# Will this change to a Trainium2 kernel pass its check?

The kernel runs 3 model parts in a row (tinyllama, hgrn, minicpm2) on the 8 cores of one Trainium2 chip. It is written with Tile and Bass and kept as a source tree under src/, which a build step joins into one file. The check builds it, runs it in the instruction-level simulator with the race detector on, and compares the outputs with a reference. The source before the change passes.

## The change

~~~diff
--- a/src/common/boxes.py
+++ b/src/common/boxes.py
@@ -1,17 +1,23 @@
 from src.common.arena import Buf
-from src.common.chunks import COUNT, WIDTH
+from src.common.chunks import COUNT, HALF, HALVES, WIDTH
 from src.common.types import BF16, CORES, F32, P
+HID_TILES = 8
 PLAN = [
     *[Buf(f"box{c}{i}", (P, CORES * 2 * WIDTH), BF16, "start", "end") for c in range(COUNT) for i in range(2)],
     *[Buf(f"row_box{c}{i}", (CORES, WIDTH), F32, "start", "end") for c in range(COUNT) for i in range(2)],
+    *[Buf(f"y_box{i}", (HALF, CORES, 2 * P), BF16, "start", "end") for i in range(HALVES)],
+    Buf("hid_box", (P, CORES * HID_TILES * WIDTH), BF16, "start", "end"),
 ]
 class Boxes:
     def __init__(self, arena):
         self.wide = [[arena.take(f"box{c}{i}") for i in range(2)] for c in range(COUNT)]
         self.rows = [[arena.take(f"row_box{c}{i}") for i in range(2)] for c in range(COUNT)]
+        self.y = [arena.take(f"y_box{i}") for i in range(HALVES)]
+        self.hid = arena.take("hid_box")
         self.turn, self.row_turn = [0] * COUNT, [0] * COUNT
     def all(self):
-        return [box[:] for kind in (self.wide, self.rows) for pair in kind for box in pair]
+        pairs = [box for kind in (self.wide, self.rows) for pair in kind for box in pair]
+        return [box[:] for box in (*pairs, *self.y, self.hid)]
     def next(self, c, width=WIDTH, parts=2):
         box = self.wide[c][self.turn[c] % 2]
         self.turn[c] += 1
@@ -20,4 +26,7 @@
         box = self.rows[c][self.row_turn[c] % 2]
         self.row_turn[c] += 1
         return box[:]
+    def hidden(self, first, tiles):
+        lo, n = first * CORES * WIDTH, tiles * CORES * WIDTH
+        return self.hid[:, lo : lo + n].rearrange("p (r i t) -> p r i t", r=CORES, i=tiles)
 
--- a/src/common/exchange.py
+++ b/src/common/exchange.py
@@ -1,8 +1,8 @@
+from src.common.stream import SYNC
 from src.common.types import CORES
 CHIP = [list(range(CORES))]
-MOVES = 32
+MOVES = 48
 SPREAD = "R p j t -> S p R j t"
-DEAL = "R p S j t -> S p R j t"
 ROWS = "R p t -> S (R p) t"
 class Line:
     def __init__(self, tc, boxes):
@@ -10,19 +10,10 @@
         with tc.collective(replica_groups=CHIP, shared_outs=boxes, sems=MOVES, stream="line") as self.cc:
             self.cc.wait_entry_barrier(synchronizes=boxes)
             self.free = list(self.cc.sems)
-    def gather(self, dst, src, pattern=SPREAD):
-        self._move(dst, src, repeat=pattern)
-    def scatter(self, dst, src, pattern=DEAL):
-        self._move(dst, src, rearrange=pattern)
-    def _move(self, dst, src, **form):
+    def gather(self, dst, src, pattern=SPREAD, after=None):
         sem = self.free.pop(0)
-        inc = self.cc.remote_dma_broadcast_einops(dst, src, remote_sem=sem, **form)
-        self.cc.wait_inc(sem, inc, acquire=[dst])
-class Side:
-    def __init__(self, tc):
-        self.tc = tc
-    def gather(self, dst, src, pattern):
-        with self.tc.collective(replica_groups=CHIP, shared_outs=[dst], sems=1, stream="side") as cc:
-            inc = cc.remote_dma_broadcast_einops(dst, src, remote_sem=cc.sems[0], repeat=pattern)
-            cc.wait_inc(cc.sems[0], inc, acquire=[dst])
+        inc = self.cc.remote_dma_broadcast_einops(dst, src, remote_sem=sem, repeat=pattern)
+        if after is not None:
+            self.tc.add_manual_dep(self.cc.last_trigger.ins, after.ins.name, SYNC, reason="the receivers' buffer is free by then")
+        self.last = self.cc.wait_inc(sem, inc, acquire=[dst])
 
--- a/src/common/glu.py
+++ b/src/common/glu.py
@@ -2,8 +2,9 @@
 from src.common.matmul import accumulate
 from src.common.types import ACT, P
 class GateUp:
-    def __init__(self, kit, feed, weights, tiles, factors, hid):
+    def __init__(self, kit, feed, weights, tiles, factors, hid, box):
         self.kit, self.feed, self.weights, self.tiles, self.factors, self.hid = kit, feed, weights, tiles, factors, hid
+        self.box, self.hold = box, None
     def steps(self):
         return [lambda i=i: self.tile(i) for i in range(len(self.tiles))]
     def wave_steps(self, parts):
@@ -39,18 +40,25 @@
         nc.vector.tensor_mul(both[0:m], ps[0:m], self.factors.out[0:m].unsqueeze(1).to_broadcast([m, 2, t]))
         nc.scalar.activation(act[0:m], both[0:m, 0, :], ACT.Silu)
         nc.vector.tensor_mul(self.hid[0:m, i, :], act[0:m], both[0:m, 1, :])
-def down_steps(kit, hid, w_down, tiles, part, receivers, evac):
-    return [lambda s=s: down_pair(kit, hid, w_down, tiles, part, s, evac) for s in range(receivers)]
-def down_pair(kit, hid, w_down, tiles, part, s, evac):
-    ps = kit.bank("acc", [P, 2, hid.shape[-1]])
-    for j in range(2):
-        col = (2 * s + j) * P
-        accumulate(kit.nc, ps[:, j, :], [(w_down.at(i, col, P, m), hid[0:m, i, :]) for i, (_, m) in enumerate(tiles)])
-    evac.copy(part[:, s], ps[:])
-def close(kit, got, x1, out):
-    nc = kit.nc
-    ps = kit.bank("acc", list(x1.shape))
-    flat = [got[:, r].rearrange("p j t -> p (j t)") for r in range(got.shape[1])]
-    accumulate(nc, ps[:].rearrange("p j t -> p (j t)"), [(kit.consts.ident[:], x) for x in flat])
-    nc.vector.tensor_add(out, ps[:], x1)
+        if i % 2:
+            self.kit.line.gather(self.box[:, :, i - 1 : i + 1, :], self.hid[:, i - 1 : i + 1, :], after=self.hold)
+class Down:
+    def __init__(self, kit, box, w_down, tiles, x1, out):
+        self.kit, self.box, self.w, self.tiles, self.x1, self.out = kit, box, w_down, tiles, x1, out
+    def steps(self):
+        pairs = range(0, len(self.tiles), 2)
+        return [*[lambda i=i: self.pair(i) for i in pairs], self.leave]
+    def pair(self, first):
+        nc, t, last = self.kit.nc, self.out.shape[-1], len(self.tiles)
+        if first == 0:
+            self.ps = self.kit.bank("acc", [P, 2, t])
+        for r in range(self.box.shape[1]):
+            for i in range(first, min(first + 2, last)):
+                m = self.tiles[i][1]
+                for j in range(2):
+                    begin, end = first == r == i == j == 0, r == self.box.shape[1] - 1 and i == last - 1
+                    lhsT = self.w.at(r * last + i, j * P, P, m)
+                    nc.tensor.matmul(self.ps[:, j, :], lhsT, self.box[0:m, r, i, :], start=begin, stop=end, skip_group_check=True)
+    def leave(self):
+        self.kit.nc.vector.tensor_add(self.out, self.ps[:], self.x1)
 
--- a/src/common/kit.py
+++ b/src/common/kit.py
@@ -14,7 +14,6 @@
     stream: object
     boxes: object
     line: object
-    side: object
     consts: object = None
     vectors: object = None
     kept: dict = field(default_factory=dict)
--- a/src/common/outputs.py
+++ b/src/common/outputs.py
@@ -1,17 +1,16 @@
-from src.common.arena import Buf
 from src.common.chunks import HALF, HALVES, WIDTH
-from src.common.types import BF16, CORES, P
-PLAN = [Buf("y_all", (HALF, CORES, HALVES, 2 * P), BF16, "t_ffn1", "end")]
+from src.common.types import BF16, P
 def send(kit, c, y, tok, out):
-    nc, got = kit.nc, kit.arena.again("y_all")
+    nc = kit.nc
     ps = kit.bank("tr", [HALF, HALVES, 2, P], dtype=BF16)
     for i in range(HALVES):
         for j in range(2):
             nc.tensor.transpose(ps[:, i, j, :], y[:, j, i * HALF : (i + 1) * HALF], kit.consts.ident[:])
     nc.scalar.copy(tok[:], ps[:].rearrange("p i j f -> p i (j f)"))
-    kit.side.gather(got[:], tok[:], "R p i f -> S p R i f")
     owners = out.shape[-1] // (2 * P)
-    dst = out[c * WIDTH : (c + 1) * WIDTH, :].rearrange("(i p) (r f) -> p r i f", p=HALF, r=owners)
-    for i in range(HALVES):
-        nc.sync.dma_start(out=dst[:, :, i, :], in_=got[:, 0:owners, i, :])
+    for i, got in enumerate(kit.boxes.y):
+        kit.line.gather(got[:], tok[:, i, :], "R p f -> S p R f")
+        lo = c * WIDTH + i * HALF
+        store = nc.sync.dma_start(out=out[lo : lo + HALF, :].rearrange("p (r f) -> p r f", r=owners), in_=got[:, 0:owners, :])
+    return store
 
--- a/src/common/weights.py
+++ b/src/common/weights.py
@@ -8,9 +8,9 @@
 def bufs(name, k, n, parts, born, dies, p=P):
     return [Buf(f"{name}.{i}", (p, b - a, n), BF16, born, dies) for i, (a, b) in enumerate(part_sizes(k, parts))]
 class Weights:
-    def __init__(self, kit, name, k, parts):
+    def __init__(self, kit, name, k, parts, tiles=None):
         self.ranges = part_sizes(k, parts)
-        self.tiles = [kit.take(f"{name}.{i}") for i in range(parts)]
+        self.tiles = tiles or [kit.take(f"{name}.{i}") for i in range(parts)]
         self.place = {kk: (i, kk - a) for i, (a, b) in enumerate(self.ranges) for kk in range(a, b)}
     def at(self, k, lo, n, p=P):
         i, kk = self.place[k]
--- a/src/common/workspace.py
+++ b/src/common/workspace.py
@@ -1,7 +1,7 @@
 from src.common.arena import Buf
 from src.common.chunks import WIDTH
 from src.common.types import F32, P
-RING = 3
+RING = 2
 PLAN = [
     *[Buf(f"glu_both{i}", (P, 2, WIDTH), F32, "start", "end") for i in range(RING)],
     *[Buf(f"glu_act{i}", (P, WIDTH), F32, "start", "end") for i in range(RING)],
--- a/src/hgrn/close.py
+++ b/src/hgrn/close.py
@@ -1,8 +1,4 @@
-from src.common import glu, outputs
-def run(kit, c):
-    y = kit.take(f"h_y{c}")
-    glu.close(kit, kit.kept["h_got"][c], kit.kept["h_x1"][c][:], y[:])
-    kit.kept.setdefault("h_y", []).append(y)
+from src.common import outputs
 def store(kit, c):
-    outputs.send(kit, c, kit.kept["h_y"][c], kit.take(f"h_y_tok{c}"), kit.outs[1])
+    return outputs.send(kit, c, kit.kept["h_y"][c], kit.take(f"h_y_tok{c}"), kit.outs[1])
 
--- a/src/hgrn/config.py
+++ b/src/hgrn/config.py
@@ -16,6 +16,5 @@
     "hgrn_b_f": (ALL,),
     "hgrn_w_mgate": (None, ALL),
     "hgrn_w_mup": (None, ALL),
-    "hgrn_w_mdown": (ALL, None),
 }
 
--- a/src/hgrn/enter.py
+++ b/src/hgrn/enter.py
@@ -13,4 +13,5 @@
     kit.line.gather(ss_all, ss[:], ROWS)
     kit.line.gather(gy_all, gy[:])
     kit.kept.setdefault("h_in", []).append((gy_all, ss_all))
+    return kit.line.last
 
--- a/src/hgrn/ffn.py
+++ b/src/hgrn/ffn.py
@@ -1,27 +1,25 @@
 from src.common import glu, norms
-from src.common.evac import Evac
-from src.common.types import P
+from src.common.stream import Load
+from src.common.types import CORES, P
 from src.common.weights import Weights, rows, zipped
-from src.hgrn.config import D, HID_TILES, KT, OWNERS
+from src.hgrn.config import D, HID_TILES, KT, OWN, OWNERS
 def loads(kit):
     kit.kept["h_w_gu"] = pair = [Weights(kit, f"h_w_{name}", KT, 1) for name in ("gate", "up")]
     return zipped(*[w.loads((0, rows(kit.ins[f"hgrn_w_m{name}"]))) for w, name in zip(pair, ("gate", "up"))])
 def down_loads(kit):
-    kit.kept["h_w_down"] = w = Weights(kit, "h_w_down", len(HID_TILES), 1)
-    return w.loads((0, rows(kit.ins["hgrn_w_mdown"])))
+    tile = kit.take("h_w_down.0")
+    kit.kept["h_w_down"] = Weights(kit, "h_w_down", CORES * len(HID_TILES), 1, [tile])
+    return [Load(tile, ((tile[:], rows(kit.ins["hgrn_w_mdown"][:, kit.own_clipped(OWN, D)])),), own=True)]
 def gate_up(kit, c):
     gx_all, ss_all = kit.kept["h_feed"][c]
     rstd, hid = kit.take(f"h_rstd{c}"), kit.take(f"h_hid{c}")
     factors = norms.Factors(kit, ss_all[0:OWNERS, :], kit.take(f"h_rstd_col{c}"), rstd, D)
     feed = [(k, P, gx_all[:, k // 2, k % 2, :]) for k in range(KT)]
-    kit.kept.setdefault("h_hid", []).append(hid)
-    return glu.GateUp(kit, feed, kit.kept["h_w_gu"], HID_TILES, factors, hid).steps()
+    return glu.GateUp(kit, feed, kit.kept["h_w_gu"], HID_TILES, factors, hid, box(kit, c))
+def box(kit, c):
+    return kit.boxes.hidden(c * len(HID_TILES), len(HID_TILES))
 def down(kit, c):
-    part = kit.take(f"h_part{c}")
-    kit.nc.gpsimd.memset(part[:, OWNERS:], 0.0)
-    def send():
-        got = kit.boxes.next(c)
-        kit.line.scatter(got, part[:])
-        kit.kept.setdefault("h_got", []).append(got)
-    return glu.down_steps(kit, kit.kept["h_hid"][c], kit.kept["h_w_down"], HID_TILES, part, OWNERS, Evac(kit.nc)) + [send]
+    y = kit.take(f"h_y{c}")
+    kit.kept.setdefault("h_y", []).append(y)
+    return glu.Down(kit, box(kit, c), kit.kept["h_w_down"], HID_TILES, kit.kept["h_x1"][c][:], y[:]).steps()
 
--- a/src/hgrn/oproj.py
+++ b/src/hgrn/oproj.py
@@ -13,7 +13,7 @@
     got = kit.boxes.next(c)[0:CT]
     kit.line.gather(got, kit.kept["h_mixT"][c][:])
     kit.kept.setdefault("h_mix_all", []).append(got)
-def run(kit, c):
+def run(kit, c, after=None):
     nc = kit.nc
     w, mix, y = kit.kept["h_w_o"], kit.kept["h_mix_all"][c], kit.kept["t_y"][c]
     t = mix.shape[-1]
@@ -28,7 +28,7 @@
     norms.square_sums(kit, [sq[:, j, :] for j in range(2)], ss[:])
     gx_all, ss_all = kit.boxes.next(c), kit.boxes.next_row(c)
     kit.line.gather(ss_all, ss[:], ROWS)
-    kit.line.gather(gx_all, gx[:])
+    kit.line.gather(gx_all, gx[:], after=after)
     kit.kept.setdefault("h_x1", []).append(x1)
     kit.kept.setdefault("h_feed", []).append((gx_all, ss_all))
 
--- a/src/hgrn/plan.py
+++ b/src/hgrn/plan.py
@@ -3,19 +3,21 @@
 from src.common.chunks import HALF, HALVES, WIDTH
 from src.common.types import BF16, CORES, F32, P
 from src.hgrn.config import CH, CT, D, HID, HID_TILES, KT, OWN
+SCRATCH = ("pre", "side", "keep", "lose", "feed")
 PLAN = [
     *weights.bufs("h_w_yuf", KT, 3 * CH, 1, "t_attend", "h_mix"),
     Buf("h_w_o", (CT, 2 * CORES, OWN), BF16, "t_attend", "h_mix"),
     *weights.bufs("h_w_gate", KT, HID, 1, "t_attend", "h_ffn"),
     *weights.bufs("h_w_up", KT, HID, 1, "t_attend", "h_ffn"),
-    *weights.bufs("h_w_down", len(HID_TILES), D, 1, "t_mix", "h_ffn"),
+    *weights.bufs("h_w_down", CORES * len(HID_TILES), OWN, 1, "h_project", "h_ffn"),
     Buf("h_half_bias", (CT, 2), F32, "start", "h_mix"),
     *each("h_gy", (P, 2, WIDTH), BF16, "t_ffn1", "h_project"),
     *each("h_sq0", (P, 2, WIDTH), BF16, "t_ffn1", "h_project"),
     *each("h_ss0", (1, WIDTH), F32, "t_ffn1", "h_project"),
     *each("h_rstd0_col", (HALF, HALVES), F32, "h_project", "h_mix"),
     *each("h_rstd0", (P, WIDTH), F32, "h_project", "h_mix"),
-    *[b for m in range(2) for name in ("pre", "side", "keep", "lose", "feed", "trail") for b in each(f"h_{name}{m}_", (CT, 3 if name == "pre" else 1, WIDTH), F32, "h_project", "h_mix")],
+    *[Buf(f"h_{name}{m}", (CT, 3 if name == "pre" else 1, WIDTH), F32, "h_project", "h_mix") for m in range(2) for name in SCRATCH],
+    *[b for m in range(2) for b in each(f"h_trail{m}_", (CT, 1, WIDTH), F32, "h_project", "h_mix")],
     *each("h_mixT", (CT, 2, WIDTH), BF16, "h_project", "h_mix"),
     *each("h_x1", (P, 2, WIDTH), F32, "h_mix", "h_close"),
     *each("h_sq", (P, 2, WIDTH), BF16, "h_mix", "h_mix"),
@@ -24,8 +26,7 @@
     *each("h_rstd_col", (HALF, HALVES), F32, "h_ffn", "h_ffn"),
     *each("h_rstd", (P, WIDTH), F32, "h_ffn", "h_ffn"),
     *each("h_hid", (P, len(HID_TILES), WIDTH), BF16, "h_ffn", "h_ffn"),
-    *each("h_part", (P, CORES, 2, WIDTH), BF16, "h_ffn", "h_close"),
-    *each("h_y", (P, 2, WIDTH), BF16, "h_close", "m_qkv"),
-    *each("h_y_tok", (HALF, HALVES, OWN), BF16, "h_close", "m_qkv"),
+    *each("h_y", (P, 2, WIDTH), BF16, "h_ffn", "m_ffn"),
+    *each("h_y_tok", (HALF, HALVES, OWN), BF16, "m_attend", "m_ffn"),
 ]
 
--- a/src/hgrn/project.py
+++ b/src/hgrn/project.py
@@ -29,7 +29,8 @@
     scan(kit, c, m, ps, factors.out, mixT)
 def scan(kit, c, m, ps, rstd, mixT):
     nc = kit.nc
-    pre, side, keep, lose, feed, trail = (kit.take(f"h_{name}{m}_{c}") for name in ("pre", "side", "keep", "lose", "feed", "trail"))
+    pre, side, keep, lose, feed = (kit.arena.again(f"h_{name}{m}") for name in ("pre", "side", "keep", "lose", "feed"))
+    trail = kit.take(f"h_trail{m}_{c}")
     for i in range(3):
         nc.vector.tensor_mul(pre[:, i, :], ps[i][:], rstd[0:CT])
     nc.scalar.activation(side[:, 0], pre[:, 0, :], ACT.Silu)
--- a/src/minicpm2/oproj.py
+++ b/src/minicpm2/oproj.py
@@ -6,7 +6,7 @@
 def loads(kit):
     kit.kept["m_w_o"] = w = kit.take("m_w_o")
     return [whole(w, kit.ins["minicpm2_w_o"].rearrange("(g e) n -> e g n", e=E))]
-def run(kit):
+def run(kit, after=None):
     nc = kit.nc
     w, mix, part, got = kit.kept.pop("m_w_o"), kit.take("m_mix"), kit.take("m_part"), kit.boxes.next(COUNT - 1, B, KT)
     one = kit.bank("acc", [E, B * G])
@@ -16,7 +16,7 @@
     for m in range(KT):
         accumulate(nc, ps[:, m, :], [(w[:, g, m * P : (m + 1) * P], mix[:, :, g]) for g in range(G)])
     nc.scalar.copy(part[:], ps[:])
-    kit.line.gather(got, part[:])
+    kit.line.gather(got, part[:], after=after)
     kit.kept["m_x1"] = x1 = kit.take("m_x1")
     add_parts(kit, got, kit.kept["m_x"], x1[:])
 def add_parts(kit, got, x, out):
--- a/src/minicpm2/plan.py
+++ b/src/minicpm2/plan.py
@@ -5,10 +5,10 @@
 ROW = PAST + 1
 QKV = G * 2 * E + 2 * E + E
 PLAN = [
-    *weights.bufs("m_k_sb", B, POS_TILES * E, CACHE_PARTS, "h_project", "h_close"),
-    Buf("m_v_sb", (P, B, POS_TILES * E), BF16, "h_mix", "m_attend"),
+    *weights.bufs("m_k_sb", B, POS_TILES * E, CACHE_PARTS, "h_project", "h_ffn"),
+    Buf("m_v_sb", (P, B, POS_TILES * E), BF16, "h_ffn", "m_attend"),
     Buf("m_kT", (P, PAIRS, ROW), BF16, "h_ffn", "m_attend"),
-    Buf("m_w_once", (P, KT, (G + 2) * E), BF16, "h_mix", "h_close"),
+    Buf("m_w_once", (P, KT, (G + 2) * E), BF16, "h_mix", "h_ffn"),
     Buf("m_w_qkv", (P, KT, QKV), BF16, "h_ffn", "m_qkv"),
     Buf("m_w_o", (E, G, D), BF16, "h_ffn", "m_mix"),
     *weights.bufs("m_w_gate", KT, HID, 1, "h_close", "m_ffn"),
--- a/src/schedule.py
+++ b/src/schedule.py
@@ -1,9 +1,9 @@
-from src.common import boxes, consts, outputs, steps, workspace
+from src.common import boxes, consts, steps, workspace
 from src.common.arena import Arena
 from src.common.banks import Banks
 from src.common.chunks import COUNT
 from src.common.evac import Evac
-from src.common.exchange import Line, Side
+from src.common.exchange import Line
 from src.common.kit import Kit
 from src.common.stream import Stream
 from src.common.types import PE
@@ -31,11 +31,11 @@
 from src.tinyllama import qkv as t_qkv
 from src.tinyllama import vectors as t_vectors
 def run(tc, ins, outs):
-    plan = [*consts.PLAN, *workspace.PLAN, *boxes.PLAN, *outputs.PLAN, *t_plan.PLAN, *h_plan.PLAN, *m_plan.PLAN]
+    plan = [*consts.PLAN, *workspace.PLAN, *boxes.PLAN, *t_plan.PLAN, *h_plan.PLAN, *m_plan.PLAN]
     with tc.sbuf_pool(name="arena", bufs=1) as sbuf, tc.psum_pool(name="banks", bufs=1) as psum:
         arena = Arena(sbuf, plan)
         mail = boxes.Boxes(arena)
-        kit = Kit(tc, tc.nc, ins, outs, arena, Banks(psum), Stream(tc), mail, Line(tc, mail.all()), Side(tc))
+        kit = Kit(tc, tc.nc, ins, outs, arena, Banks(psum), Stream(tc), mail, Line(tc, mail.all()))
         with tc.manual_schedule(engines={PE}):
             first_loads(kit)
             first_layer(kit)
@@ -71,47 +71,46 @@
     for c in range(COUNT):
         mark = t_oproj.run(kit, c)
     push(late[6:] + t_ffn.down_loads(kit), after=mark)
-    wave = t_ffn.gate_up(kit, 0).wave_steps(4)
-    steps.run(wave)
-    tail = t_ffn.gate_up(kit, 1).steps()
-    steps.run(tail[:2])
+    steps.run(t_ffn.gate_up(kit, 0).wave_steps(4))
+    second = t_ffn.gate_up(kit, 1)
+    tail = second.steps()
+    steps.run(tail[:1])
     push(h_project.loads(kit) + h_oproj.loads(kit) + h_ffn.loads(kit))
     steps.run(t_ffn.down(kit, 0))
-    push(h_ffn.down_loads(kit))
-    steps.run(steps.weave(tail[2:], {2: [lambda: hand_over(kit, 0)]}))
+    second.hold = h_enter.run(kit, 0)
+    steps.run(tail[1:])
     push(m_cache.key_loads(kit))
     steps.run(t_ffn.down(kit, 1))
-def hand_over(kit, c):
-    t_close.run(kit, c)
-    h_enter.run(kit, c)
 def second_layer(kit):
+    push = kit.stream.push
+    push(h_ffn.down_loads(kit))
     steps.run(h_project.steps(kit, 0))
     h_oproj.send(kit, 0)
-    hand_over(kit, 1)
-    t_close.store(kit, 0)
-    h_oproj.run(kit, 0)
+    h_enter.run(kit, 1)
+    stored = t_close.store(kit, 0)
+    h_oproj.run(kit, 0, after=stored)
     steps.run(h_project.steps(kit, 1))
     h_oproj.send(kit, 1)
-    t_close.store(kit, 1)
-    kit.stream.push(m_qkv.loads(kit) + m_cache.value_loads(kit))
-    steps.run(h_ffn.gate_up(kit, 0))
+    push(m_qkv.loads(kit) + m_cache.value_loads(kit))
+    steps.run(h_ffn.gate_up(kit, 0).steps())
+    stored = t_close.store(kit, 1)
     h_oproj.run(kit, 1)
-    steps.run(h_ffn.down(kit, 0))
     m_cache.turn_keys(kit, Evac(kit.nc))
     m_setup.blanks(kit)
     m_qkv.double(kit)
-    steps.run(h_ffn.gate_up(kit, 1))
+    second = h_ffn.gate_up(kit, 1)
+    second.hold = stored
+    steps.run(second.steps())
+    steps.run(h_ffn.down(kit, 0))
     steps.run(h_ffn.down(kit, 1))
-    kit.stream.push(m_oproj.loads(kit) + m_ffn.loads(kit))
-    h_close.run(kit, 0)
-    h_close.run(kit, 1)
+    push(m_oproj.loads(kit) + m_ffn.loads(kit))
 def third_layer(kit):
     m_qkv.enter(kit)
-    h_close.store(kit, 0)
-    h_close.store(kit, 1)
     m_qkv.run(kit)
     m_attention.run(kit)
-    m_oproj.run(kit)
+    stored = h_close.store(kit, 0)
+    m_oproj.run(kit, after=stored)
     m_ffn.run(kit)
+    h_close.store(kit, 1)
     m_close.run(kit)
 
--- a/src/tinyllama/close.py
+++ b/src/tinyllama/close.py
@@ -1,8 +1,4 @@
-from src.common import glu, outputs
-def run(kit, c):
-    y = kit.take(f"t_y{c}")
-    glu.close(kit, kit.kept["t_got"][c], kit.kept["t_x1"][c][:], y[:])
-    kit.kept.setdefault("t_y", []).append(y)
+from src.common import outputs
 def store(kit, c):
-    outputs.send(kit, c, kit.kept["t_y"][c], kit.take(f"t_y_tok{c}"), kit.outs[0])
+    return outputs.send(kit, c, kit.kept["t_y"][c], kit.take(f"t_y_tok{c}"), kit.outs[0])
 
--- a/src/tinyllama/config.py
+++ b/src/tinyllama/config.py
@@ -17,6 +17,6 @@
     "tinyllama_g_m": (ALL,),
     "tinyllama_w_gate": (None, ALL),
     "tinyllama_w_up": (None, ALL),
-    "tinyllama_w_down": (ALL, None),
+    "tinyllama_w_down": (None, ALL),
 }
 
--- a/src/tinyllama/ffn.py
+++ b/src/tinyllama/ffn.py
@@ -1,5 +1,4 @@
 from src.common import glu, norms
-from src.common.evac import Evac
 from src.common.stream import Load
 from src.common.types import CORES, P
 from src.common.weights import Weights, rows, zipped
@@ -8,21 +7,26 @@
     kit.kept["t_w_gu"] = pair = [Weights(kit, f"t_w_{name}", KT, GU_PARTS) for name in ("gate", "up")]
     return zipped(*[w.loads((0, rows(kit.ins[f"tinyllama_w_{name}"]))) for w, name in zip(pair, ("gate", "up"))])
 def down_loads(kit):
-    kit.kept["t_w_down"] = w = Weights(kit, "t_w_down", len(HID_TILES), len(HID_TILES))
-    src = kit.ins["tinyllama_w_down"]
-    return [Load(tile, ((tile[0:m, 0, :], src[lo : lo + m, :]),)) for tile, (lo, m) in zip(w.tiles, HID_TILES)]
+    kit.kept["t_w_down"] = w = Weights(kit, "t_w_down", CORES * len(HID_TILES), 2)
+    src = kit.ins["tinyllama_w_down"].rearrange("(r n) f -> n r f", r=CORES)
+    out = []
+    for part, tile in enumerate(w.tiles):
+        by_core = tile[:].rearrange("p (r i) f -> p r i f", i=len(HID_TILES))
+        cores = slice(part * CORES // 2, (part + 1) * CORES // 2)
+        out.append(Load(tile, tuple((by_core[0:m, :, i, :], src[lo : lo + m, cores]) for i, (lo, m) in enumerate(HID_TILES))))
+    return out
 def gate_up(kit, c):
     gx_all, ss_all = kit.kept["t_feed"][c]
     rstd, hid = kit.take(f"t_rstd{c}"), kit.take(f"t_hid{c}")
+    last, m = len(HID_TILES) - 1, HID_TILES[-1][1]
+    kit.nc.gpsimd.memset(hid[m:P, last, :], 0.0)
     factors = norms.Factors(kit, ss_all, kit.take(f"t_rstd_col{c}"), rstd, D)
     feed = [(2 * r + j, P, gx_all[:, r, j, :]) for r in range(CORES) for j in range(2)]
-    kit.kept.setdefault("t_hid", []).append(hid)
-    return glu.GateUp(kit, feed, kit.kept["t_w_gu"], HID_TILES, factors, hid)
+    return glu.GateUp(kit, feed, kit.kept["t_w_gu"], HID_TILES, factors, hid, box(kit))
+def box(kit):
+    return kit.boxes.hidden(0, len(HID_TILES))
 def down(kit, c):
-    part = kit.take(f"t_part{c}")
-    def send():
-        got = kit.boxes.next(c)
-        kit.line.scatter(got, part[:])
-        kit.kept.setdefault("t_got", []).append(got)
-    return glu.down_steps(kit, kit.kept["t_hid"][c], kit.kept["t_w_down"], HID_TILES, part, CORES, Evac(kit.nc)) + [send]
+    y = kit.take(f"t_y{c}")
+    kit.kept.setdefault("t_y", []).append(y)
+    return glu.Down(kit, box(kit), kit.kept["t_w_down"], HID_TILES, kit.kept["t_x1"][c][:], y[:]).steps()
 
--- a/src/tinyllama/plan.py
+++ b/src/tinyllama/plan.py
@@ -35,9 +35,8 @@
     *each("t_rstd", (P, WIDTH), F32, "t_ffn", "t_ffn1"),
     *weights.bufs("t_w_gate", KT, HID, GU_PARTS, "start", "t_ffn1"),
     *weights.bufs("t_w_up", KT, HID, GU_PARTS, "start", "t_ffn1"),
-    *weights.bufs("t_w_down", len(HID_TILES), D, len(HID_TILES), "start", "t_ffn1"),
+    *weights.bufs("t_w_down", CORES * len(HID_TILES), OWN, 2, "start", "t_ffn1"),
     *each("t_hid", (P, len(HID_TILES), WIDTH), BF16, "t_ffn", "t_ffn1"),
-    *each("t_part", (P, CORES, 2, WIDTH), BF16, "t_ffn", "h_project"),
     *each("t_y", (P, 2, WIDTH), BF16, "t_ffn1", "h_mix"),
     *each("t_y_tok", (HALF, HALVES, OWN), BF16, "h_project", "h_mix"),
 ]
~~~

## Review

The first question is what the schedule before the change does, and in which order it runs the steps of the first two layers.

~~~text
$ cat -n src/schedule.py | sed -n '30,109p'
30	from src.tinyllama import plan as t_plan
31	from src.tinyllama import qkv as t_qkv
32	from src.tinyllama import vectors as t_vectors
33	def run(tc, ins, outs):
34	    plan = [*consts.PLAN, *workspace.PLAN, *boxes.PLAN, *outputs.PLAN, *t_plan.PLAN, *h_plan.PLAN, *m_plan.PLAN]
35	    with tc.sbuf_pool(name="arena", bufs=1) as sbuf, tc.psum_pool(name="banks", bufs=1) as psum:
36	        arena = Arena(sbuf, plan)
37	        mail = boxes.Boxes(arena)
38	        kit = Kit(tc, tc.nc, ins, outs, arena, Banks(psum), Stream(tc), mail, Line(tc, mail.all()), Side(tc))
39	        with tc.manual_schedule(engines={PE}):
40	            first_loads(kit)
41	            first_layer(kit)
42	            second_layer(kit)
43	            third_layer(kit)
44	def first_loads(kit):
45	    push = kit.stream.push
46	    push(t_embed.loads(kit))
47	    kit.start()
48	    t_embed.small_loads(kit)
49	    push(t_qkv.loads(kit) + t_oproj.loads(kit))
50	    t_vectors.add(kit)
51	    h_vectors.add(kit)
52	    m_setup.vectors(kit)
53	def first_layer(kit):
54	    push = kit.stream.push
55	    t_embed.run(kit)
56	    t_qkv.run(kit)
57	    late = t_ffn.loads(kit)
58	    push(late[:6])
59	    kit.vectors.finish()
60	    h_project.biases(kit)
61	    m_setup.matrices(kit)
62	    t_attention.start(kit)
63	    t_attention.scores(kit, 0)
64	    t_attention.scores(kit, 1)
65	    t_attention.mix(kit, 0)
66	    t_attention.scores(kit, 2)
67	    t_attention.mix(kit, 1)
68	    t_oproj.send(kit, 0)
69	    t_attention.mix(kit, 2)
70	    t_oproj.send(kit, 1)
71	    for c in range(COUNT):
72	        mark = t_oproj.run(kit, c)
73	    push(late[6:] + t_ffn.down_loads(kit), after=mark)
74	    wave = t_ffn.gate_up(kit, 0).wave_steps(4)
75	    steps.run(wave)
76	    tail = t_ffn.gate_up(kit, 1).steps()
77	    steps.run(tail[:2])
78	    push(h_project.loads(kit) + h_oproj.loads(kit) + h_ffn.loads(kit))
79	    steps.run(t_ffn.down(kit, 0))
80	    push(h_ffn.down_loads(kit))
81	    steps.run(steps.weave(tail[2:], {2: [lambda: hand_over(kit, 0)]}))
82	    push(m_cache.key_loads(kit))
83	    steps.run(t_ffn.down(kit, 1))
84	def hand_over(kit, c):
85	    t_close.run(kit, c)
86	    h_enter.run(kit, c)
87	def second_layer(kit):
88	    steps.run(h_project.steps(kit, 0))
89	    h_oproj.send(kit, 0)
90	    hand_over(kit, 1)
91	    t_close.store(kit, 0)
92	    h_oproj.run(kit, 0)
93	    steps.run(h_project.steps(kit, 1))
94	    h_oproj.send(kit, 1)
95	    t_close.store(kit, 1)
96	    kit.stream.push(m_qkv.loads(kit) + m_cache.value_loads(kit))
97	    steps.run(h_ffn.gate_up(kit, 0))
98	    h_oproj.run(kit, 1)
99	    steps.run(h_ffn.down(kit, 0))
100	    m_cache.turn_keys(kit, Evac(kit.nc))
101	    m_setup.blanks(kit)
102	    m_qkv.double(kit)
103	    steps.run(h_ffn.gate_up(kit, 1))
104	    steps.run(h_ffn.down(kit, 1))
105	    kit.stream.push(m_oproj.loads(kit) + m_ffn.loads(kit))
106	    h_close.run(kit, 0)
107	    h_close.run(kit, 1)
108	def third_layer(kit):
109	    m_qkv.enter(kit)
~~~

The schedule shows one Line for collectives, one Side, a Stream for loads, and manual order on PE. Hazards to settle include arena overlap or overflow, and the single hid_box being reused by both chunks. How does Arena place tiles and free their bytes?

~~~text
$ cat -n src/common/arena.py | sed -n '1,80p'
1	from dataclasses import dataclass
2	from concourse import mybir
3	from src.common.chunks import COUNT
4	from src.common.epochs import INDEX
5	ALIGN = 64
6	LIMIT = 207 * 1024
7	@dataclass(frozen=True)
8	class Buf:
9	    name: str
10	    shape: tuple
11	    dtype: object
12	    born: str
13	    dies: str
14	    @property
15	    def bytes(self):
16	        n = mybir.dt.size(self.dtype)
17	        for extent in self.shape[1:]:
18	            n *= extent
19	        return -(-n // ALIGN) * ALIGN
20	    def meets(self, other):
21	        return INDEX[self.born] <= INDEX[other.dies] and INDEX[other.born] <= INDEX[self.dies]
22	def each(name, shape, dtype, born, dies):
23	    return [Buf(f"{name}{c}", shape, dtype, born, dies) for c in range(COUNT)]
24	def pack(bufs):
25	    at, placed = {}, []
26	    for b in sorted(bufs, key=lambda b: (INDEX[b.born] - INDEX[b.dies], -b.bytes)):
27	        taken = sorted((at[p.name], at[p.name] + p.bytes) for p in placed if p.meets(b))
28	        spot = 0
29	        for lo, hi in taken:
30	            if spot + b.bytes <= lo:
31	                break
32	            spot = max(spot, hi)
33	        at[b.name] = spot
34	        placed.append(b)
35	    top = max(at[b.name] + b.bytes for b in bufs)
36	    assert top <= LIMIT, f"the plan needs {top} bytes a partition"
37	    return at
38	class Arena:
39	    def __init__(self, pool, bufs):
40	        self.pool, self.bufs, self.at = pool, {b.name: b for b in bufs}, pack(bufs)
41	        assert len(self.bufs) == len(bufs), "two buffers of one name"
42	    def take(self, name):
43	        b = self.bufs.pop(name)
44	        return self.pool.tile(list(b.shape), b.dtype, name=name, offset=self.at[name])
45	    def again(self, name):
46	        b = self.bufs[name]
47	        return self.pool.tile(list(b.shape), b.dtype, name=name, offset=self.at[name])
48	    def take_chunks(self, name, count):
49	        return [self.take(f"{name}{i}") for i in range(count)]
~~~

Arena places tiles by epoch interval and asserts a top of 207*1024 bytes. Hazards: m_v_sb is now born h_ffn though pushed before h_oproj.run(1), so bytes of tiles that die in h_mix could be shared; y_box and hid_box reuse by peers. What are the epochs and config sizes?

~~~text
$ grep -rnE '^[A-Z][A-Z_0-9, ]* ?= |^    "[a-z_0-9]+",|epoch' src
src/minicpm2/config.py:2:B = 24
src/minicpm2/config.py:3:PAIRS = 12
src/minicpm2/config.py:4:D = 1536
src/minicpm2/config.py:5:KT = 12
src/minicpm2/config.py:6:G = 3
src/minicpm2/config.py:7:E = 64
src/minicpm2/config.py:8:PAST = 640
src/minicpm2/config.py:9:POS_TILES = 5
src/minicpm2/config.py:10:CACHE_PARTS = 4
src/minicpm2/config.py:11:HEADS = B * G
src/minicpm2/config.py:12:HID = 480
src/minicpm2/config.py:13:HID_TILES = 4
src/minicpm2/config.py:14:SCALE = 0.125
src/minicpm2/config.py:15:DEPTH = 0.194
src/minicpm2/config.py:16:OWNERS = 6
src/minicpm2/config.py:17:SHARDS = {
src/minicpm2/plan.py:5:ROW = PAST + 1
src/minicpm2/plan.py:6:QKV = G * 2 * E + 2 * E + E
src/minicpm2/plan.py:7:PLAN = [
src/minicpm2/ffn.py:7:STARTS = [*range(0, (HID_TILES - 1) * P, P), HID - P]
src/minicpm2/ffn.py:8:SKIP = (HID_TILES - 1) * P - STARTS[-1]
src/minicpm2/qkv.py:8:Q, K = G * 2 * E, 2 * E
src/common/outputs.py:4:PLAN = [Buf("y_all", (HALF, CORES, HALVES, 2 * P), BF16, "t_ffn1", "end")]
src/common/arena.py:4:from src.common.epochs import INDEX
src/common/arena.py:5:ALIGN = 64
src/common/arena.py:6:LIMIT = 207 * 1024
src/common/banks.py:2:BANK_BYTES = 2048
src/common/banks.py:3:RINGS = {"acc": (0, 1, 2, 3, 4, 5), "wide": (0, 2, 4), "tr": (6, 7)}
src/common/stream.py:3:RING = 24
src/common/stream.py:4:SYNC = mybir.DependencyInfo(mybir.DependencyClass.Sync, mybir.DependencyReason.DATA)
src/common/epochs.py:1:ORDER = (
src/common/epochs.py:2:    "start",
src/common/epochs.py:3:    "t_qkv",
src/common/epochs.py:4:    "t_attend",
src/common/epochs.py:5:    "t_mix",
src/common/epochs.py:6:    "t_ffn",
src/common/epochs.py:7:    "t_ffn1",
src/common/epochs.py:8:    "h_project",
src/common/epochs.py:9:    "h_mix",
src/common/epochs.py:10:    "h_ffn",
(101 lines in all)
~~~

Beside the constants, the complete hgrn plan is needed to place the tiles around m_v_sb. Which hgrn buffers die in h_mix and how large are they?

~~~text
$ cat -n src/hgrn/plan.py | sed -n '1,40p'
1	from src.common import weights
2	from src.common.arena import Buf, each
3	from src.common.chunks import HALF, HALVES, WIDTH
4	from src.common.types import BF16, CORES, F32, P
5	from src.hgrn.config import CH, CT, D, HID, HID_TILES, KT, OWN
6	PLAN = [
7	    *weights.bufs("h_w_yuf", KT, 3 * CH, 1, "t_attend", "h_mix"),
8	    Buf("h_w_o", (CT, 2 * CORES, OWN), BF16, "t_attend", "h_mix"),
9	    *weights.bufs("h_w_gate", KT, HID, 1, "t_attend", "h_ffn"),
10	    *weights.bufs("h_w_up", KT, HID, 1, "t_attend", "h_ffn"),
11	    *weights.bufs("h_w_down", len(HID_TILES), D, 1, "t_mix", "h_ffn"),
12	    Buf("h_half_bias", (CT, 2), F32, "start", "h_mix"),
13	    *each("h_gy", (P, 2, WIDTH), BF16, "t_ffn1", "h_project"),
14	    *each("h_sq0", (P, 2, WIDTH), BF16, "t_ffn1", "h_project"),
15	    *each("h_ss0", (1, WIDTH), F32, "t_ffn1", "h_project"),
16	    *each("h_rstd0_col", (HALF, HALVES), F32, "h_project", "h_mix"),
17	    *each("h_rstd0", (P, WIDTH), F32, "h_project", "h_mix"),
18	    *[b for m in range(2) for name in ("pre", "side", "keep", "lose", "feed", "trail") for b in each(f"h_{name}{m}_", (CT, 3 if name == "pre" else 1, WIDTH), F32, "h_project", "h_mix")],
19	    *each("h_mixT", (CT, 2, WIDTH), BF16, "h_project", "h_mix"),
20	    *each("h_x1", (P, 2, WIDTH), F32, "h_mix", "h_close"),
21	    *each("h_sq", (P, 2, WIDTH), BF16, "h_mix", "h_mix"),
22	    *each("h_gx", (P, 2, WIDTH), BF16, "h_mix", "h_ffn"),
23	    *each("h_ss", (1, WIDTH), F32, "h_mix", "h_ffn"),
24	    *each("h_rstd_col", (HALF, HALVES), F32, "h_ffn", "h_ffn"),
25	    *each("h_rstd", (P, WIDTH), F32, "h_ffn", "h_ffn"),
26	    *each("h_hid", (P, len(HID_TILES), WIDTH), BF16, "h_ffn", "h_ffn"),
27	    *each("h_part", (P, CORES, 2, WIDTH), BF16, "h_ffn", "h_close"),
28	    *each("h_y", (P, 2, WIDTH), BF16, "h_close", "m_qkv"),
29	    *each("h_y_tok", (HALF, HALVES, OWN), BF16, "h_close", "m_qkv"),
30	]
~~~

The minicpm2 plan is read for the same packing question: which tiles are born in h_mix, h_ffn and h_close, and until when do they live?

~~~text
$ cat -n src/minicpm2/plan.py | sed -n '1,60p'
1	from src.common import weights
2	from src.common.arena import Buf
3	from src.common.types import BF16, CORES, F32, P
4	from src.minicpm2.config import B, CACHE_PARTS, D, E, G, HEADS, HID, HID_TILES, KT, PAIRS, PAST, POS_TILES
5	ROW = PAST + 1
6	QKV = G * 2 * E + 2 * E + E
7	PLAN = [
8	    *weights.bufs("m_k_sb", B, POS_TILES * E, CACHE_PARTS, "h_project", "h_close"),
9	    Buf("m_v_sb", (P, B, POS_TILES * E), BF16, "h_mix", "m_attend"),
10	    Buf("m_kT", (P, PAIRS, ROW), BF16, "h_ffn", "m_attend"),
11	    Buf("m_w_once", (P, KT, (G + 2) * E), BF16, "h_mix", "h_close"),
12	    Buf("m_w_qkv", (P, KT, QKV), BF16, "h_ffn", "m_qkv"),
13	    Buf("m_w_o", (E, G, D), BF16, "h_ffn", "m_mix"),
14	    *weights.bufs("m_w_gate", KT, HID, 1, "h_close", "m_ffn"),
15	    *weights.bufs("m_w_up", KT, HID, 1, "h_close", "m_ffn"),
16	    Buf("m_w_down", (P, HID_TILES, D), BF16, "h_close", "m_ffn"),
17	    Buf("m_rot", (P, P), BF16, "start", "m_qkv"),
18	    Buf("m_pick", (P, E), BF16, "start", "m_mix"),
19	    Buf("m_spread", (B, HEADS), BF16, "start", "m_attend"),
20	    Buf("m_qb", (P, (PAIRS + 1) * HEADS), BF16, "h_close", "m_attend"),
21	    Buf("m_sq", (P, KT, B), BF16, "m_qkv", "m_ffn"),
22	    Buf("m_xg", (P, KT, B), F32, "m_qkv", "m_qkv"),
23	    Buf("m_h", (P, KT, B), BF16, "m_qkv", "m_qkv"),
24	    Buf("m_rstd_col", (B, 1), F32, "m_qkv", "m_qkv"),
25	    Buf("m_rstd", (P, B), F32, "m_qkv", "m_qkv"),
26	    Buf("m_raw", (P, G + 1, B), BF16, "m_qkv", "m_qkv"),
27	    Buf("m_v_new", (B, 2, E), BF16, "m_qkv", "m_attend"),
28	    Buf("m_v_rep", (HEADS, P), BF16, "m_qkv", "m_attend"),
29	    Buf("m_p", (HEADS, ROW), BF16, "m_attend", "m_attend"),
30	    Buf("m_top", (HEADS, 1), F32, "m_attend", "m_attend"),
31	    Buf("m_sum", (HEADS, 1), F32, "m_attend", "m_attend"),
32	    Buf("m_pT", (P, POS_TILES + 3, HEADS), BF16, "m_attend", "m_attend"),
33	    Buf("m_diag", (HEADS, 2, HEADS), BF16, "h_close", "m_attend"),
34	    Buf("m_halves", (P, HEADS), BF16, "m_attend", "m_mix"),
35	    Buf("m_mix", (E, B, G), BF16, "m_mix", "m_mix"),
36	    Buf("m_part", (P, KT, B), BF16, "m_mix", "m_ffn"),
37	    Buf("m_x1", (P, KT, B), F32, "m_mix", "m_close"),
38	    Buf("m_gx", (P, KT, B), BF16, "m_ffn", "m_ffn"),
39	    Buf("m_sq2", (P, KT, B), BF16, "m_ffn", "m_ffn"),
40	    Buf("m_rstd2", (B, 1), F32, "m_ffn", "m_ffn"),
41	    Buf("m_rstd_t", (P, B), F32, "m_ffn", "m_ffn"),
42	    Buf("m_both", (P, 2, HID_TILES, B), F32, "m_ffn", "m_ffn"),
43	    Buf("m_act", (P, HID_TILES, B), F32, "m_ffn", "m_ffn"),
44	    Buf("m_hid", (P, HID_TILES, B), BF16, "m_ffn", "m_ffn"),
45	    Buf("m_last", (P, KT, B), BF16, "m_ffn", "m_close"),
46	    Buf("m_y", (P, KT, B), BF16, "m_close", "end"),
47	    Buf("m_y_tok", (B, D), BF16, "m_close", "end"),
48	]
~~~

Epoch index order is start to h_mix, h_ffn and later; several tiles dying in h_mix and taken later (h_sq1, t_y_tok1) may share bytes with m_v_sb. How do the libraries treat a tile placed by offset over another one still in use?

~~~text
$ grep -rnE 'offset.*(overlap|alias|releas|live)|(overlap|alias).*(tile|releas)|released? (tile|after)|use.after|auto_release' docs
(library or docs, not printed)
~~~

The sizes TOKENS, HALF, HALVES, COUNT and WIDTH are needed for the packing; what are they?

~~~text
$ cat -n src/common/chunks.py | sed -n '1,12p'
1	TOKENS = 384
2	COUNT = 2
3	WIDTH = TOKENS // COUNT
4	HALF = 96
5	HALVES = WIDTH // HALF
6	def overlap(lo, hi):
7	    for c in range(COUNT):
8	        a, b = max(lo, c * WIDTH), min(hi, (c + 1) * WIDTH)
9	        if a < b:
10	            yield c, a - c * WIDTH, b - c * WIDTH, a - lo
~~~

The grep pointed to docs/trainium-docs/programming-models/02-tile.md line 48 for offset placement, and WIDTH comes to 384/2 = 192. What does the paragraph say of a tile written earlier that is accessed after the overlapping one?

~~~text
$ cat -n docs/trainium-docs/programming-models/02-tile.md | sed -n '46,50p'
(library or docs, not printed)
~~~

The Tile page says a first write waits for the last use of tiles written earlier on its bytes, so an overlap of m_v_sb with a tile that is first written later, but needed before the last use of m_v_sb, could close a cycle. The hgrn output projection decides what h_oproj.run(1) reads and writes after m_v_sb is taken; which tiles does it take and which moves does it make?

~~~text
$ cat -n src/hgrn/oproj.py | sed -n '1,36p'
1	from src.common import norms
2	from src.common.exchange import ROWS
3	from src.common.matmul import accumulate
4	from src.common.stream import Load
5	from src.common.types import ACT, ALU, CORES, P
6	from src.common.weights import rows
7	from src.hgrn.config import CT, D, OWN
8	def loads(kit):
9	    kit.kept["h_w_o"] = w = kit.take("h_w_o")
10	    src = kit.ins["hgrn_w_o"][:, kit.own_clipped(OWN, D)]
11	    return [Load(w, ((w[:], rows(src, CT)),), own=True)]
12	def send(kit, c):
13	    got = kit.boxes.next(c)[0:CT]
14	    kit.line.gather(got, kit.kept["h_mixT"][c][:])
15	    kit.kept.setdefault("h_mix_all", []).append(got)
16	def run(kit, c):
17	    nc = kit.nc
18	    w, mix, y = kit.kept["h_w_o"], kit.kept["h_mix_all"][c], kit.kept["t_y"][c]
19	    t = mix.shape[-1]
20	    ps = kit.bank("acc", [P, 2, t])
21	    x1, sq, gx, ss = (kit.take(f"h_{name}{c}") for name in ("x1", "sq", "gx", "ss"))
22	    for j in range(2):
23	        accumulate(nc, ps[:, j, :], [(w[:, 2 * r + i, j * P : (j + 1) * P], mix[:, r, i, :]) for r in range(CORES) for i in range(2)])
24	    for j in range(2):
25	        nc.vector.scalar_tensor_tensor(x1[:, j, :], ps[:, j, :], kit.vectors.col("h_b_o", j), y[:, j, :], ALU.add, ALU.add)
26	        nc.vector.tensor_scalar_mul(gx[:, j, :], x1[:, j, :], kit.vectors.col("h_g_m", j))
27	    nc.scalar.activation(sq[:], x1[:], ACT.Square)
28	    norms.square_sums(kit, [sq[:, j, :] for j in range(2)], ss[:])
29	    gx_all, ss_all = kit.boxes.next(c), kit.boxes.next_row(c)
30	    kit.line.gather(ss_all, ss[:], ROWS)
31	    kit.line.gather(gx_all, gx[:])
32	    kit.kept.setdefault("h_x1", []).append(x1)
33	    kit.kept.setdefault("h_feed", []).append((gx_all, ss_all))
~~~

Worked on those sizes, m_v_sb lands near 130112 on h_w_o, which h_oproj.run(1) reads later. What does norms.Factors write and read in sums and spread, and on which engines?

~~~text
$ cat -n src/common/norms.py | sed -n '1,50p'
1	from src.common.types import ACT, ALU, P
2	EPS = 1e-6
3	def token_factors(kit, x, junks, out, width):
4	    nc = kit.nc
5	    for j, tile in enumerate(x):
6	        if j % 2 == 0:
7	            nc.scalar.activation(junks[0], tile[:], ACT.Square, accum_out=out[:, j : j + 1])
8	        else:
9	            nc.vector.scalar_tensor_tensor(junks[1], tile[:], 1.0, tile[:], ALU.mult, ALU.mult, accum_out=out[:, j : j + 1])
10	    finish(kit, out, out, 1.0 / width)
11	def finish(kit, out, sums, scale):
12	    nc = kit.nc
13	    nc.vector.tensor_scalar(out, sums, scale, EPS, ALU.mult, ALU.add)
14	    nc.gpsimd.tensor_tensor(out, out, kit.consts.minus_half[0 : out.shape[0]].to_broadcast(list(out.shape)), ALU.pow)
15	def square_sums(kit, squares, row):
16	    nc = kit.nc
17	    ps = kit.bank("tr", [1, row.shape[-1]])
18	    for i, sq in enumerate(squares):
19	        nc.tensor.matmul(ps[:], kit.consts.ones_col[0 : sq.shape[0], :], sq, start=i == 0, stop=i == len(squares) - 1)
20	    nc.vector.tensor_copy(row, ps[:])
21	class Factors:
22	    def __init__(self, kit, sums, col, out, width):
23	        self.kit, self.part_sums, self.col, self.out, self.width = kit, sums, col, out, width
24	    def sums(self):
25	        kit, (n, parts) = self.kit, self.col.shape
26	        ps = kit.bank("tr", [n, parts])
27	        for i in range(parts):
28	            lhsT = self.part_sums[:, i * n : (i + 1) * n]
29	            kit.nc.tensor.matmul(ps[:, i : i + 1], lhsT, kit.consts.ones_rows[0 : lhsT.shape[0], 0:1], start=True, stop=True)
30	        finish(kit, self.col, ps[:], 1.0 / self.width)
31	    def spread(self):
32	        spread(self.kit, self.col, self.out)
33	def spread(kit, col, out):
34	    nc = kit.nc
35	    n, parts = col.shape
36	    ps = kit.bank("tr", [P, parts * n])
37	    for i in range(parts):
38	        nc.tensor.matmul(ps[:, i * n : (i + 1) * n], col[:, i : i + 1].to_broadcast([n, P]), kit.consts.ident_f32[0:n, 0:n], start=True, stop=True)
39	    nc.scalar.copy(out, ps[:])
~~~

norms uses only the tr ring there, so gate_up(0) fills four acc banks and h_oproj.run(1) takes the fifth. On y_box, outputs.send returns the second of two nc.sync stores, so the hold names only y_box1's store. Do the docs state that DMAs on one queue complete in order?

~~~text
$ grep -rnE '(same|one|each|per).{0,20}(queue|ring).{0,80}(in order|out of order|FIFO|any order|complet)|race detector.{0,120}(DMA|queue)|round.robin.{0,60}semaphore' docs/trainium-docs
(library or docs, not printed)
~~~

The grep pointed to docs/trainium-docs/engines/05-dma-engines.md lines 131 and 425; 425 says a completed later descriptor of one queue on one engine implies that earlier ones finished reading. How does the race detector in lib/concourse treat two DMAs of one queue, and does a wait on the later one order the earlier one's read?

~~~text
$ grep -rnE 'queue|ring|in order|FIFO|fifo' lib/concourse/race_detector.pyi
(library or docs, not printed)
~~~

race_detector.pyi lines 125 to 138 model a ring prefix as proof of earlier reads, so the later store likely covers the earlier one. Left open are Tile's handling of a manual dependency on a marker and of waits on later uses. Does the changed kernel pass?

## Verdict

1. The change replaces scattered partial sums by gathered hidden tiles in hid_box, moves the gathers of the token outputs from the Side onto the Line through y_box, and shifts epochs.
2. hid_box, tinyllama: chunk 1 overwrites chunk 0's bytes. Its sends hold on the last gy arrival of h_enter.run(0), which every peer sends after Down(0). That a manual dependency on the marker carries the arrival wait is likely, not read.
3. hid_box, hgrn: gate_up(0) follows h_project(1) on manual PE order, which needs each peer's gy of chunk 1, so Down(1) is over there.
4. y_box: the gx send, the hidden sends of chunk 1 and the minicpm2 part send wait for the returned store. Only the second store is named; the first is likely covered by ring order (race_detector.pyi lines 125-138).
5. Memory: packing by arena.py lines 24-37 stays below 211968 bytes. m_v_sb (130112 to 145472) covers h_w_o. It is read later by h_oproj.run(1), which uses a fifth acc bank. The wait for h_w_o's bytes is likely acyclic. h_rstd_col0, needed by PE, falls at 67776 on h_half_bias, not on t_y1.
6. Heaviest risk: a scheduler deadlock from point 5, open in Tile's scheduler but weighed as unlikely.

Forecast: passes.

## The check

~~~text
tile_stack_tinyllama_hgrn_minicpm2.py: 48 modules, 1400 lines
Relative error of output 0 in the simulator: 4.725e-03
Relative error of output 1 in the simulator: 6.317e-03
Relative error of output 2 in the simulator: 6.108e-03
1 passed
~~~

## What the pass rests on

The kernel passed, with relative errors from 4.725e-03 to 6.317e-03, so the marker dependency and the waits on later uses raised no failure. In the diff, both tinyllama chunks use the same bytes of hid_box. Does removing the hold that separates them make the race detector report the remote write?

Both tinyllama chunks take kit.boxes.hidden(0, 6). The hold makes the sends of chunk 1's hidden pairs wait for the gy arrivals of chunk 0, and each peer sends gy after its Down(0) has read hid_box. Without it, a core sends the first pair after its own Down(0) matmuls, which prove that the peers sent their hidden tiles but not that the peers have read the box. A remote write into hid_box should then be unordered with a peer's PE read, as a RaceCondition.

~~~diff
--- a/src/schedule.py
+++ b/src/schedule.py
@@ -77,7 +77,7 @@
     steps.run(tail[:1])
     push(h_project.loads(kit) + h_oproj.loads(kit) + h_ffn.loads(kit))
     steps.run(t_ffn.down(kit, 0))
-    second.hold = h_enter.run(kit, 0)
+    h_enter.run(kit, 0)
     steps.run(tail[1:])
     push(m_cache.key_loads(kit))
     steps.run(t_ffn.down(kit, 1))
~~~

The build should succeed and the run should end with a data race: the race detector likely reports RaceCondition on hid_box, between a peer's remote write of a chunk 1 hidden pair and a PE matmul of Down for chunk 0.

~~~text
tile_stack_tinyllama_hgrn_minicpm2.py: 48 modules, 1400 lines
E   concourse.bass_interp.WorkerRaceCondition: Worker process crashed during simulation: 1 (exit code 1), 2 (exit code 1), 3 (exit code 1), 4 (exit code 1), 5 (exit code 1), 6 (exit code 1)
E   Worker 1 raised bass_rust.RaceCondition: Multi-core race on hid_box_110: prior op issued by core 0, current op issued by core 7 (detected on core 0)
E   WRITE(hid_box_110) without proper synchronization with prior op READ(hid_box_110) which is core 0 PE instruction #1099, but this WRITE is only synchronized with core 0 PE instructions through #973.
E   Prior Instruction I-1134 :  PE Matmult out=[dt.float32@acc64_1104_set+192:[[384, 128], [1, 192]]] in=[dt.bfloat16@hid_box_110_set+8064:[[12288, 128], [1, 192]], dt.bfloat16@t_w_down.1_759_set+4736:[[6144, 128], [1, 128]]] start_tensor_calc=False stop_tensor_calc=False tile_size=(128, 128) tile_position=(0, 0) ldweights=False  layer=timed_kernel
E   Current Instruction I-1254 :  PL RemoteDMABroadcastHostgenTriggerAnt wait:S[DVE_88]>=113 out=[dt.bfloat16@hid_box_110_set:[[12288, 128], [1152, 8], [1, 384]]] in=[dt.bfloat16@t_hid1_1034_set:[[1152, 128], [1, 384]]] contiguous_bytes=768 remote_sem=136 remote_sem_name=collective_11_88 local_sem_update=SyncUpdate(sync_type='semaphore', id=173, ant_name='DMAHOSTGEN0_88', update_mode='sem-add-imm', update_value=16, update_reg=None) src_stride_d=0 src_stride_i=262144 src_stride_j=0 dst_stride_s=2304 dst_stride_i=262144 dst_stride_j=0 dim_i=128 dim_j=1 dst_shared=False cce=0 cce_dtype=0 replica_group_size=8 port_peer_only=False  layer=timed_kernel
E   Prior READ AP: PhysicalAccessPattern(ap=[[12288, 128], [1, 192]], offset=8064, dtype=dt.bfloat16, dynamic_ap_info=None, memref='hid_box_110', memsetref='hid_box_110_set', shape_register=None, bass_ap=None)
E   Current WRITE AP: PhysicalAccessPattern(ap=[[12288, 128], [1, 384]], offset=8064, dtype=dt.bfloat16, dynamic_ap_info=None, memref='hid_box_110', memsetref='hid_box_110_set', shape_register=None, bass_ap=None)
E   Shadow view of prior READ:1014
E   Shadow view of current WRITE:916
E   Prior Instruction Traceback:
E     File "test_sim_stack_tinyllama_hgrn_minicpm2.py", line 1161, in test_tile_stack_tinyllama_hgrn_minicpm2
E       _rtest()
E     File "test_sim_stack_tinyllama_hgrn_minicpm2.py", line 867, in test_tile_stack_tinyllama_hgrn_minicpm2
E       _ret = tile_stack_tinyllama_hgrn_minicpm2_kernel(tc, ins, outs)
E     File "src/main.py:8, in tile_stack_tinyllama_hgrn_minicpm2_kernel
E       schedule__run(tc, ins, outs)
E     File "src/schedule.py:41, in schedule__run
E       schedule__first_layer(kit)
E     File "src/schedule.py:79, in schedule__first_layer
E       common_steps__run(tinyllama_ffn__down(kit, 0))
E     File "src/common/steps.py:3, in common_steps__run
E       step()
E     File "src/common/glu.py:50, in <lambda>
E       return [*[lambda i=i: self.pair(i) for i in pairs], self.leave]
E     File "src/common/glu.py:61, in pair
E       nc.tensor.matmul(self.ps[:, j, :], lhsT, self.box[0:m, r, i, :], start=begin, stop=end, skip_group_check=True)
E   Current Instruction Traceback:
E     File "test_sim_stack_tinyllama_hgrn_minicpm2.py", line 1161, in test_tile_stack_tinyllama_hgrn_minicpm2
E       _rtest()
E     File "test_sim_stack_tinyllama_hgrn_minicpm2.py", line 867, in test_tile_stack_tinyllama_hgrn_minicpm2
E       _ret = tile_stack_tinyllama_hgrn_minicpm2_kernel(tc, ins, outs)
E     File "src/main.py:8, in tile_stack_tinyllama_hgrn_minicpm2_kernel
E       schedule__run(tc, ins, outs)
E     File "src/schedule.py:41, in schedule__run
E       schedule__first_layer(kit)
E     File "src/schedule.py:81, in schedule__first_layer
E       common_steps__run(tail[1:])
E     File "src/common/steps.py:3, in common_steps__run
E       step()
E     File "src/common/glu.py:9, in <lambda>
...
E       trigger = self.tc.nc.gpsimd.remote_dma_broadcast_einops(
E     File "concourse/bass.py", line 830, in remote_dma_broadcast_einops
E   (The other workers' errors are in this exception's `raised`, and on stderr.)
1 failed
~~~

## Why

In src/tinyllama/ffn.py both chunks use kit.boxes.hidden(0, 6), so chunk 1's sends overwrite bytes of hid_box that Down reads for chunk 0. In src/schedule.py, second.hold takes the marker of chunk 0's gy gather, and Line.gather ties each chunk 1 hidden trigger to it; that gather sends data made from Down's output. With the hold the check passed. With only that hold removed, the race detector raised RaceCondition on hid_box: core 7's write was not ordered after core 0's PE read in Down.pair. The runs do not isolate the holds on the y_box stores or the placement of m_v_sb and h_hid0. In these runs, the second tinyllama chunk's reuse of hid_box held with its sends tied to gy arrivals that follow the peers' reads, and raced without that tie; the source before the change had no hid_box.

Read before the verdict: src/schedule.py:30-109, src/common/arena.py:1-80, src/hgrn/plan.py:1-40, src/minicpm2/plan.py:1-60, src/common/chunks.py:1-12, docs/trainium-docs/programming-models/02-tile.md:46-50, src/hgrn/oproj.py:1-36, src/common/norms.py:1-50.
